# Will this change to a Trainium2 kernel pass its check?

The kernel runs 3 model parts in a row (bertb, ebf, cerebras) on the 8 cores of one Trainium2 chip. It is written with Tile and Bass and kept as a source tree under src/, which a build step joins into one file. The check builds it, runs it in the instruction-level simulator with the race detector on, and compares the outputs with a reference. The source before the change passes.

## The change

~~~diff
--- a/src/bertb/ffn.py
+++ b/src/bertb/ffn.py
@@ -15,9 +15,8 @@
     for name in ("recv", "x1T", "hidT"):
         k.nc.gpsimd.memset(k.t[name][:, :, LOC:], 0.0).then_inc(k.s.pool, 1)
     return n._replace(pool=n.pool + 4)
-def project(k, n):
+def residual(k):
     nc, s, t = k.nc, k.s, k.t
-    wo = [k.u[f"bertb_wo{h}"] for h in range(2)]
     nc.tensor.wait_ge(s.first["own"], 64)
     nc.tensor.wait_ge(s.first["rows0"], 32)
     nc.tensor.wait_ge(s.att["mx"], 2 * 16)
@@ -27,9 +26,12 @@
             part = slice(384 * b, 384 * b + 384)
             accumulate(nc, ps, [(t["ident"][0:rows, 0:m], t["own"][0:rows, i, part])], stop=False)
             accumulate(nc, ps, [(t["ones"][:, 0:m], t["rows0"][:, B_O + 384 * b : B_O + 384 * b + 384])], start=False, stop=False)
+def project(k, n):
+    nc, s, t = k.nc, k.s, k.t
+    wo = [k.u[f"bertb_wo{h}"] for h in range(2)]
     for w in wo:
         stream.arrived(nc.tensor, s, w)
-    warm(k, 1, 12)
+    warm(k, 5, 10)
     nc.tensor.wait_ge(s.rx["mix0a"], 16)
     nc.tensor.wait_ge(s.rx["mix0b"], 16)
     nc.tensor.wait_ge(s.pool, n.pool)
--- a/src/bertb/plan.py
+++ b/src/bertb/plan.py
@@ -41,7 +41,7 @@
         ("tmp1", [120, D], F32, 29952),
     ]
     return A.table(arena, A.WORK, A.END, first + over_xs + ffn)
-PE_PROJECT, PE_VEC, PE_ATTEND, PE_OUT, PE_NORM, PE_UP, PE_DOWN, PE_END = 0, 16, 19, 22, 24, 28, 52, 57
+PE_PROJECT, PE_ATTEND, PE_VEC, PE_OUT, PE_NORM, PE_UP, PE_DOWN, PE_END = 0, 16, 19, 22, 24, 28, 52, 57
 ATT = {"sc": 32, "mx": 32, "nm": 16, "rw": 16, "rc": 5, "st": 50, "ex": 50, "av": 50, "mv": 5}
 B_KQV, B_O, B_DOWN = 0, 576, 1344
 def units(ins):
--- /dev/null
+++ b/src/cerebras/fold.py
@@ -0,0 +1,47 @@
+from src.cerebras.plan import B_V
+from src.common import stream
+from src.common.mm import accumulate, cols
+from src.common.types import ALU
+from src.common.vec import column
+def bias_column(k, n):
+    b = column("cerebras_b_a")
+    k.nc.vector.tensor_copy(k.t["ba2"][:], k.t["vec"][:, b : b + 12]).then_inc(k.s.dve, 1)
+    return n._replace(dve=n.dve + 1)
+def keys_queries(k, n, bank):
+    nc, s, t = k.nc, k.s, k.t
+    nc.tensor.wait_ge(s.dve, n.dve)
+    for j, name in enumerate("qk"):
+        w = k.u[f"cerebras_{name}"]
+        stream.arrived(nc.tensor, s, w)
+        for a in range(2):
+            ps = k.arena.bank(bank, 128, 1, 2 * j + a)
+            op = accumulate(nc, ps, [(w.tensor[:, c, 128 * a : 128 * a + 128], t["ba2"][:, c : c + 1]) for c in range(12)])
+    op.then_inc(s.pe, 1)
+    nc.vector.wait_ge(s.pe, n.pe + 1)
+    bias = t["vec"][:, column("cerebras_b_q") : column("cerebras_b_k") + 2]
+    nc.vector.tensor_tensor(t["bqk2"][:], k.arena.bank(bank, 128, 4), bias, ALU.add).then_inc(s.dve, 1)
+    return n._replace(pe=n.pe + 1, dve=n.dve + 1)
+def values(k, n, bank):
+    nc, s, t = k.nc, k.s, k.t
+    w = k.u["cerebras_v"]
+    stream.arrived(nc.tensor, s, w)
+    row = k.arena.bank(bank, 1, 256)
+    accumulate(nc, row, [(t["ba2"][:, c : c + 1], w.tensor[:, c, :]) for c in range(12)]).then_inc(s.pe, 1)
+    nc.vector.wait_ge(s.first["row2"], 64)
+    nc.vector.wait_ge(s.pe, n.pe + 1)
+    b_v = t["rows2"][0:1, B_V : B_V + 256]
+    nc.vector.tensor_tensor(b_v, row, b_v, ALU.add).then_inc(s.dve, 1)
+    return n._replace(pe=n.pe + 1, dve=n.dve + 1)
+def weights(k, n, names, pe):
+    nc, s = k.nc, k.s
+    gain = cols(k.t["vec"], column("cerebras_g_a"), 12)
+    nc.vector.wait_ge(s.pe, pe)
+    for j, name in enumerate(names):
+        w, dve = k.u[f"cerebras_{name}"].tensor, n.dve + 12 * j
+        for c in range(6):
+            nc.vector.tensor_scalar(w[:, c], w[:, c], gain[c], None, ALU.mult).then_inc(s.dve, 1)
+        for c in range(6):
+            nc.vector.wait_ge(s.dve, dve + c + 1)
+            nc.vector.scalar_tensor_tensor(w[:, c], w[:, c + 6], gain[c + 6], w[:, c], ALU.mult, ALU.add).then_inc(s.dve, 1)
+    return n._replace(dve=n.dve + 12 * len(names))
+
--- a/src/cerebras/plan.py
+++ b/src/cerebras/plan.py
@@ -17,7 +17,9 @@
     return A.table(
         arena, A.WORK, A.END,
         [
-            ("hT", [128, 12, T], BF16, 0),
+            ("hx", [128, 6, T], BF16, 0),
+            ("ba2", [128, 12], BF16, 35488),
+            ("bqk2", [128, 4], F32, 35520),
             ("rows2", [128, 640], BF16, 9632),
             ("kc", [128, 2, T], BF16, 10912),
             ("qa2", [128, T], BF16, 11936),
@@ -50,7 +52,8 @@
         w = ins[f"cerebras_w_{name}"]
         a = w[:, bass.ds(pid % 2 * 256, 128)].rearrange("(k p) n -> p k n", p=128)
         b = w[:, 128:256].rearrange("(k p) n -> p k n", p=128)
-        out.append(Unit(f"cerebras_{name}", [128, 12, 256], [((heads, heads, slice(0, 128)), a), ((heads, heads, slice(128, 256)), b)], PE_PROJECT + 2 * i + 2))
+        parts = [((heads, heads, slice(0, 128)), a), ((heads, heads, slice(128, 256)), b)]
+        out.append(Unit(f"cerebras_{name}", [128, 12, 256], parts, PE_PROJECT + 2 * i + 2))
     rows = lambda name: ins[f"cerebras_w_{name}"][:, :].rearrange("(k p) n -> p k n", p=128)
     out.append(Unit("cerebras_o", [128, 12, COLS], by_chunks(rows("o"), 6), PE_NORM))
     for b in range(2):
--- a/src/cerebras/project.py
+++ b/src/cerebras/project.py
@@ -1,55 +1,42 @@
 from src.cerebras.config import SCALE, T
 from src.cerebras.plan import B_V
-from src.common import stream
 from src.common.mm import accumulate, cols, warm
 from src.common.types import ACT, ALU
-from src.common.vec import column
-def gains(k, n):
-    nc, s, t = k.nc, k.s, k.t
-    gain, bias = cols(t["vec"], column("cerebras_g_a"), 12), cols(t["vec"], column("cerebras_b_a"), 12)
-    nc.vector.wait_ge(s.rx["hand"], 16)
-    nc.scalar.wait_ge(s.rx["hand"], 16)
-    for c in range(12):
-        src = t["hand_all"][:, :, c % 6, :]
-        dst = t["hT"][:, c, :].rearrange("p (r q) -> p r q", r=8)
-        if c % 2:
-            nc.scalar.activation(out=dst, in_=src, func=ACT.Identity, bias=bias[c], scale=gain[c]).then_inc(s.act, 1)
-        else:
-            nc.vector.tensor_scalar(dst, src, gain[c], bias[c], ALU.mult, ALU.add).then_inc(s.dve, 1)
-    return n._replace(dve=n.dve + 6, act=n.act + 6)
-def transposed(k, n, name, bank):
-    nc, s, t = k.nc, k.s, k.t
-    w = k.u[f"cerebras_{name}"]
-    stream.arrived(nc.tensor, s, w)
+def transposed(k, name, bank):
+    w = k.u[f"cerebras_{name}"].tensor
     for a in range(2):
-        accumulate(nc, k.arena.bank(bank + a, 128, T), [(w.tensor[:, c, 128 * a : 128 * a + 128], t["hT"][:, c, :]) for c in range(12)]).then_inc(s.pe, 1)
+        pairs = [(w[:, c, 128 * a : 128 * a + 128], k.t["hand_all"][:, :, c, :]) for c in range(6)]
+        accumulate(k.nc, k.arena.bank(bank + a, 128, T), pairs).then_inc(k.s.pe, 1)
 def emit(k, n):
     nc, s, t = k.nc, k.s, k.t
-    warm(k, 7, 14)
+    bias = cols(t["bqk2"], 0, 4)
     nc.tensor.wait_ge(s.dve, n.dve)
     nc.tensor.wait_ge(s.act, n.act)
-    bk, bq = cols(t["vec"], column("cerebras_b_k"), 2), cols(t["vec"], column("cerebras_b_q"), 2)
-    transposed(k, n, "k", 1)
+    warm(k, 7, 10)
+    nc.tensor.wait_ge(s.rx["hand"], 16)
+    transposed(k, "k", 1)
+    nc.vector.wait_ge(s.rx["hand"], 16)
+    dst = t["hx"][:].rearrange("p c (r q) -> p c r q", r=8)
+    nc.vector.tensor_copy(dst, t["hand_all"][:].rearrange("p r c q -> p c r q")).then_inc(s.dve, 1)
     nc.vector.wait_ge(s.pe, n.pe + 1)
-    nc.vector.tensor_scalar(t["kc"][:, 0, :], k.arena.bank(1, 128, T), bk[0], None, ALU.add).then_inc(s.dve, 1)
+    nc.vector.tensor_scalar(t["kc"][:, 0, :], k.arena.bank(1, 128, T), bias[2], None, ALU.add).then_inc(s.dve, 1)
     nc.scalar.wait_ge(s.pe, n.pe + 2)
-    nc.scalar.activation(out=t["kc"][:, 1, :], in_=k.arena.bank(2, 128, T), func=ACT.Identity, bias=bk[1]).then_inc(s.act, 1)
-    transposed(k, n, "q", 3)
+    nc.scalar.activation(out=t["kc"][:, 1, :], in_=k.arena.bank(2, 128, T), func=ACT.Identity, bias=bias[3]).then_inc(s.act, 1)
+    transposed(k, "q", 3)
     nc.vector.wait_ge(s.pe, n.pe + 4)
-    nc.vector.tensor_scalar(t["qa2"][:], k.arena.bank(3, 128, T), bq[0], SCALE, ALU.add, ALU.mult).then_inc(s.dve, 1)
-    nc.vector.tensor_scalar(t["qb_raw"][:], k.arena.bank(4, 128, T), bq[1], SCALE, ALU.add, ALU.mult).then_inc(s.dve, 1)
-    nc.vector.wait_ge(s.dve, n.dve + 3)
+    nc.vector.tensor_scalar(t["qa2"][:], k.arena.bank(3, 128, T), bias[0], SCALE, ALU.add, ALU.mult).then_inc(s.dve, 1)
+    nc.vector.tensor_scalar(t["qb_raw"][:], k.arena.bank(4, 128, T), bias[1], SCALE, ALU.add, ALU.mult).then_inc(s.dve, 1)
+    nc.vector.wait_ge(s.dve, n.dve + 4)
     nc.vector.tensor_scalar(t["qb2"][:], t["qb_raw"][:, 0:128], t["par"][:, 1:2], None, ALU.mult).then_inc(s.dve, 1)
-    nc.vector.wait_ge(s.dve, n.dve + 4)
+    nc.vector.wait_ge(s.dve, n.dve + 5)
     nc.vector.scalar_tensor_tensor(t["qb2"][:], t["qb_raw"][:, 128:256], t["par"][:, 0:1], t["qb2"][:], ALU.mult, ALU.add).then_inc(s.dve, 1)
+    nc.tensor.wait_ge(s.dve, n.dve + 1)
     w = k.u["cerebras_v"]
-    stream.arrived(nc.tensor, s, w)
-    nc.tensor.wait_ge(s.first["row2"], 64)
     for i in range(2):
         ps = k.arena.bank(5 + i, 128, T)
         accumulate(nc, ps, [(t["ones"][:, 0:128], t["rows2"][:, B_V : B_V + 256])], stop=False)
-        accumulate(nc, ps, [(t["hT"][:, c, 128 * i : 128 * i + 128], w.tensor[:, c, :]) for c in range(12)], start=False).then_inc(s.pe, 1)
+        accumulate(nc, ps, [(t["hx"][:, c, 128 * i : 128 * i + 128], w.tensor[:, c, :]) for c in range(6)], start=False).then_inc(s.pe, 1)
         nc.scalar.wait_ge(s.pe, n.pe + 5 + i)
         nc.scalar.copy(t["vc"][:, i, :], ps).then_inc(s.act, 1)
-    return n._replace(pe=n.pe + 6, dve=n.dve + 5, act=n.act + 3)
+    return n._replace(pe=n.pe + 6, dve=n.dve + 6, act=n.act + 3)
 
--- a/src/ebf/hand.py
+++ b/src/ebf/hand.py
@@ -1,7 +1,7 @@
 from src.common import exchange, norm
-from src.common.mm import halves, warm
+from src.common.mm import halves
 from src.ebf.config import EPS
-def emit(k, n):
+def norm_rows(k, n):
     nc, s, t = k.nc, k.s, k.t
     m, x = 32, t["y1"][0:32, :]
     nc.gpsimd.wait_ge(s.tx, 96)
@@ -12,14 +12,18 @@
     nc.vector.wait_ge(s.act, n.act)
     norm.stats(nc, s, n.dve, n.pool, halves(x), t["stat"], m, 0, EPS, t["par"], shift=False)
     norm.apply(nc, s, n.dve + 3, n.pool + 2, t["xhat3"][:], x, t["stat"], m, 0)
-    warm(k, 1, 8)
-    nc.tensor.wait_ge(s.dve, n.dve + 4)
+    return n._replace(dve=n.dve + 4, pool=n.pool + 2)
+def send(k, n, dve):
+    nc, s, t = k.nc, k.s, k.t
+    m = 32
+    nc.tensor.wait_ge(s.dve, dve)
     for c in range(6):
         op = nc.tensor.transpose(k.arena.bank16(0, 128, m, m * c), t["xhat3"][:, 128 * c : 128 * c + 128], t["ident"][0:m, 0:m])
     op.then_inc(s.pe, 1)
     nc.vector.wait_ge(s.pe, n.pe + 1)
     nc.vector.tensor_copy(t["hand_own"][:].rearrange("p c q -> p (c q)"), k.arena.bank16(0, 128, 6 * m)).then_inc(s.dve, 1)
-    nc.gpsimd.wait_ge(s.dve, n.dve + 5)
-    exchange.gather(k, t["hand_all"][:].rearrange("p r c q -> p r (c q)"), t["hand_own"][:].rearrange("p c q -> p (c q)"), "hand", "R p f -> S p R f")
-    return n._replace(dve=n.dve + 5, pool=n.pool + 2, pe=n.pe + 1)
+    nc.gpsimd.wait_ge(s.dve, n.dve + 1)
+    to, mine = t["hand_all"][:].rearrange("p r c q -> p r (c q)"), t["hand_own"][:].rearrange("p c q -> p (c q)")
+    exchange.gather(k, to, mine, "hand", "R p f -> S p R f")
+    return n._replace(dve=n.dve + 1, pe=n.pe + 1)
 
--- a/src/ebf/mlp.py
+++ b/src/ebf/mlp.py
@@ -1,5 +1,5 @@
 from src.common import norm, stream, transpose
-from src.common.mm import accumulate, cols, halves, pair, warm
+from src.common.mm import accumulate, cols, halves, pair
 from src.common.types import ACT
 from src.common.vec import column
 from src.ebf.config import D, EPS, OWN
@@ -12,8 +12,10 @@
     norm.apply(nc, s, n.dve + 3, n.pool + 2, halves(t["xhat2"][:]), x, t["stat"], OWN, 0)
     nc.scalar.wait_ge(s.dve, n.dve + 4)
     nc.scalar.copy(halves(t["x2"][:]), x).then_inc(s.act, 1)
-    warm(k, 2, 8)
-    nc.tensor.wait_ge(s.dve, n.dve + 4)
+    return n._replace(dve=n.dve + 4, pool=n.pool + 2, act=n.act + 1)
+def turn(k, n, dve):
+    nc, s, t = k.nc, k.s, k.t
+    nc.tensor.wait_ge(s.dve, dve)
     transpose.to_psum(nc, s, k.arena, t["xhat2"], t["ident"], OWN, (0, 1))
     outs = [t["h2T"][:, c, :] for c in range(6)]
     gain, bias = cols(t["vec"], column("ebf_g_m"), 6), cols(t["vec"], column("ebf_b_m"), 6)
@@ -21,11 +23,11 @@
     transpose.out_dve(nc, s, k.arena, outs, gain, bias, OWN, 0)
     nc.scalar.wait_ge(s.pe, n.pe + 2)
     transpose.out_act(nc, s, k.arena, outs, gain, bias, OWN, 1)
-    return n._replace(dve=n.dve + 7, pool=n.pool + 2, act=n.act + 4, pe=n.pe + 2)
-def up(k, n):
+    return n._replace(dve=n.dve + 3, act=n.act + 3, pe=n.pe + 2)
+def up(k, n, dve):
     nc, s, t = k.nc, k.s, k.t
     bias = cols(t["vec"], column("ebf_b_mup"), 12)
-    nc.tensor.wait_ge(s.dve, n.dve)
+    nc.tensor.wait_ge(s.dve, dve)
     nc.tensor.wait_ge(s.act, n.act)
     for h in range(12):
         w = k.u[f"ebf_up{h // 6}"]
--- a/src/ebf/plan.py
+++ b/src/ebf/plan.py
@@ -14,10 +14,10 @@
 PE_PROJECT = PE_ATTEND + 7
 PE_MERGE = PE_PROJECT + 8
 PE_NORM_M = PE_MERGE + 4
-PE_UP = PE_NORM_M + 2
+PE_UP = PE_NORM_M + 3
 PE_DOWN = PE_UP + 12
 PE_HAND = PE_DOWN + 1
-PE_END = PE_HAND + 1
+PE_END = PE_HAND + 2
 B_V, B_MERGE, B_DOWN = 0, 768, 1536
 PB = 1552
 def tensors(arena):
--- a/src/schedule.py
+++ b/src/schedule.py
@@ -2,6 +2,7 @@
 from src.bertb import attend, ffn, load, norms, output, project
 from src.bertb import plan as bertb_plan
 from src.cerebras import attend as cer_attend
+from src.cerebras import fold
 from src.cerebras import load as cer_load
 from src.cerebras import mlp as cer_mlp
 from src.cerebras import out as cer_out
@@ -53,18 +54,19 @@
     n = project.frames(k, n)
     n = project.emit(k, n)
     n = project.half_of_b(k, n)
-    n = vec.transpose(nc, s, n, k.arena, t["vec_rows"], t["ident"], t["vec"], 0)
-    n = taps.gate(k, n)
     n = attend.emit(k, n)
     n = attend.send_a(k, n)
     attend.send_b(k)
     n = ffn.pads(k, n)
     load.late_sync(k)
     ebf_load.rows(k, n.pool)
-    n = taps.merge(k, n)
+    ffn.residual(k)
+    n = vec.transpose(nc, s, n, k.arena, t["vec_rows"], t["ident"], t["vec"], 1)
     n = ffn.project(k, n)
     stream.load(nc, s, [u for u in k.u.values() if bertb_plan.PE_OUT < u.after <= ebf_plan.PE_ATTEND])
     n = norms.norm_a(k, n)
+    n = taps.gate(k, n)
+    n = taps.merge(k, n)
     before_up = n
     ffn.up(k, n)
     n = ffn.down(k, before_up)
@@ -87,18 +89,26 @@
     stream.load(k.nc, k.s, [u for u in k.u.values() if u.after > ebf_plan.PE_ATTEND])
     n = merge.project(k, n)
     n = merge.emit(k, n)
+    n = fold.bias_column(k, n)
     n = mlp.norm_m(k, n)
+    normed = n.dve
+    n = fold.keys_queries(k, n, 3)
+    n = mlp.turn(k, n, normed)
     before_up = n
-    mlp.up(k, n)
-    n = mlp.down(k, before_up)
-    n = hand.emit(k, n)
+    mlp.up(k, n, n.dve)
+    n = fold.weights(k, n, "kq", ebf_plan.PE_NORM_M + 1)
+    n = mlp.down(k, before_up._replace(dve=n.dve))
+    n = hand.norm_rows(k, n)
+    normed = n.dve
+    n = fold.values(k, n, 1)
+    n = hand.send(k, n, normed)
+    n = fold.weights(k, n, "v", ebf_plan.PE_HAND + 1)
     ebf_output.send(k, n)
     exchange.collect(k, "out0", output.SENDS)
     return n
 def cerebras(k, n, pid):
     n = cer_load.masks(k, n)
     cer_load.residual(k, pid)
-    n = cer_project.gains(k, n)
     n = cer_project.emit(k, n)
     n = cer_attend.emit(k, n)
     n = cer_out.emit(k, n)
~~~

## Review

The diff reorders calls in src/schedule.py: vec.transpose moves after attend and takes bank 1 instead of 0, and taps.gate and taps.merge move behind norms.norm_a. The question is what order the unchanged schedule has around these calls.

~~~text
$ cat -n src/schedule.py | sed -n '24,103p'
24	        arena = A.Arena(nc, stack)
25	        t = consts.tensors(arena) | bertb_plan.tensors(arena) | ebf_plan.tensors(arena) | cer_plan.tensors(arena)
26	        shapes = {"y0": [1280, 768], "y1": [768, 768], "y1_all": [256, 768], "xpad": [264, 768], "pbpad": [12, ebf_plan.PB]}
27	        dram = {name: nc.dram_tensor(f"{name}_rows", shape, BF16) for name, shape in shapes.items()}
28	        pid = nc.sync.partition_id()
29	        units = stream.place(arena, bertb_plan.units(ins) + ebf_plan.units(ins, dram["pbpad"], pid) + cer_plan.units(ins, pid))
30	        k = Kernel(nc, sems.alloc(tc), t, units, arena, ins, dram)
31	        done = {(k.s.done, 1): [dram["y0"][:]], (k.s.done, 2): [dram["y1"][:]], (k.s.done, 3): [t["y2_all0"][:]]}
32	        rest = [x[:] for name, x in t.items() if name != "y2_all0"] + [u.tensor[:] for u in units.values()]
33	        done[k.s.done, 4] = rest + [arena.psum[:]] + [dram[x][:] for x in ("y1_all", "xpad", "pbpad")]
34	        with tc.tile_critical(name="stack", done=done):
35	            n = bertb(k, pid)
36	            n = ebf(k, n, pid)
37	            cerebras(k, n, pid)
38	        store(tc, outs, dram, t)
39	def bertb(k, pid):
40	    nc, s, t = k.nc, k.s, k.t
41	    n = Counts()
42	    consts.load_id(nc, s, t)
43	    load.first_act(k)
44	    load.first_sync(k)
45	    n = consts.emit(nc, s, n, t)
46	    load.first_pool(k)
47	    load.rows_sync(k)
48	    load.own_sync(k, pid)
49	    vec.load(nc, s, k.ins, t["vec_rows"])
50	    cer_load.columns(k, pid)
51	    ebf_load.position_bias(k)
52	    stream.load(nc, s, [u for u in k.u.values() if u.after <= bertb_plan.PE_OUT])
53	    n = project.frames(k, n)
54	    n = project.emit(k, n)
55	    n = project.half_of_b(k, n)
56	    n = vec.transpose(nc, s, n, k.arena, t["vec_rows"], t["ident"], t["vec"], 0)
57	    n = taps.gate(k, n)
58	    n = attend.emit(k, n)
59	    n = attend.send_a(k, n)
60	    attend.send_b(k)
61	    n = ffn.pads(k, n)
62	    load.late_sync(k)
63	    ebf_load.rows(k, n.pool)
64	    n = taps.merge(k, n)
65	    n = ffn.project(k, n)
66	    stream.load(nc, s, [u for u in k.u.values() if bertb_plan.PE_OUT < u.after <= ebf_plan.PE_ATTEND])
67	    n = norms.norm_a(k, n)
68	    before_up = n
69	    ffn.up(k, n)
70	    n = ffn.down(k, before_up)
71	    n = norms.norm_m1(k, n, bertb_plan.PE_END - 1)
72	    return taps.select(k, n)
73	def ebf(k, n, pid):
74	    n = norm_in.emit(k, n)
75	    n = ebf_project.keys(k, n)
76	    n = ebf_project.values(k, n)
77	    ebf_project.send(k, n)
78	    n = norms.norm_m0(k, n, bertb_plan.PE_END)
79	    output.send(k, n)
80	    n = gate.up(k, n)
81	    n = ebf_project.queries(k, n)
82	    n = gate.scale(k, n)
83	    n = taps.late_pads(k, n)
84	    n = ebf_attend.emit(k, n)
85	    n = cer_load.zero(k, n)
86	    cer_load.rows(k, n, pid)
87	    stream.load(k.nc, k.s, [u for u in k.u.values() if u.after > ebf_plan.PE_ATTEND])
88	    n = merge.project(k, n)
89	    n = merge.emit(k, n)
90	    n = mlp.norm_m(k, n)
91	    before_up = n
92	    mlp.up(k, n)
93	    n = mlp.down(k, before_up)
94	    n = hand.emit(k, n)
95	    ebf_output.send(k, n)
96	    exchange.collect(k, "out0", output.SENDS)
97	    return n
98	def cerebras(k, n, pid):
99	    n = cer_load.masks(k, n)
100	    cer_load.residual(k, pid)
101	    n = cer_project.gains(k, n)
102	    n = cer_project.emit(k, n)
103	    n = cer_attend.emit(k, n)
~~~

The unchanged schedule calls vec.transpose with bank 0 at line 56, before attend.emit, and norms.norm_a runs at line 67. The diff keeps the name vec.transpose but passes bank 1 after ffn.residual. The question is which banks the function in src/common/vec.py writes, which engines it uses and what each of them waits for.

~~~text
$ cat -n src/common/vec.py | sed -n '1,45p'
1	from concourse import bass
2	COLUMNS = [
3	    ("bertb_b_up", 24), ("ebf_g_a", 6), ("ebf_b_a", 6), ("ebf_g_g", 6), ("ebf_b_g", 6), ("ebf_b_q", 6), ("ebf_b_k", 6),
4	    ("ebf_b_in", 24), ("ebf_b_o", 6), ("ebf_b_out", 6), ("bertb_g_a", 6), ("bertb_b_a", 6), ("ebf_g_m", 6), ("ebf_b_m", 6), (None, 8),
5	    ("ebf_g_s", 12), ("ebf_b_s", 12), ("ebf_taps", 84), ("ebf_b_mup", 12), (None, 8),
6	    ("ebf_merge_taps", 36), ("cerebras_g_a", 12), ("cerebras_b_a", 12), ("cerebras_g_m", 12), ("cerebras_b_m", 12),
7	    ("cerebras_b_q", 2), ("cerebras_b_k", 2), ("cerebras_b_up", 6), (None, 34),
8	]
9	BY_CORE = ("cerebras_b_q", "cerebras_b_k")
10	N_DMA = sum(name is not None for name, _ in COLUMNS) - len(BY_CORE)
11	def column(name):
12	    c = 0
13	    for other, n in COLUMNS:
14	        if other == name:
15	            return c
16	        c += n
17	    raise KeyError(name)
18	def load(nc, s, ins, rows):
19	    nc.sync.wait_ge(s.dve, 2)
20	    for name, n in COLUMNS:
21	        if name and name not in BY_CORE:
22	            c = column(name)
23	            nc.sync.dma_start(out=rows[c % 128 : c % 128 + n, c // 128, :], in_=bass.AP(ins[name], 0, [[128, n], [1, 128]])).then_inc(
24	                s.first["vec"], 16
25	            )
26	def transpose(nc, s, n, arena, rows, ident, vec, bank):
27	    nc.tensor.wait_ge(s.first["vec"], 16 * N_DMA)
28	    nc.tensor.wait_ge(s.first["vec2"], 64)
29	    for i in range(3):
30	        nc.tensor.transpose(arena.bank16(bank, 128, 128, 128 * i), rows[:, i, :], ident[:]).then_inc(s.pe, 1)
31	    nc.vector.wait_ge(s.pe, n.pe + 3)
32	    nc.vector.tensor_copy(vec[:], arena.bank16(bank, 128, 384)).then_inc(s.dve, 1)
33	    return n._replace(pe=n.pe + 3, dve=n.dve + 1)
~~~

Lines 29-32 show vec.transpose writing PSUM of the given bank from the tensor engine, with no wait for earlier readers of that bank, then a vector copy to vec. The diff puts it between ffn.residual, which leaves accumulations open, and ffn.project. The question is which banks the residual rows occupy in src/bertb/ffn.py and which counts ffn.project, ffn.up and ffn.down wait for.

~~~text
$ cat -n src/bertb/ffn.py | sed -n '1,80p'
1	from src.bertb.config import LOC, WIDE
2	from src.bertb.plan import B_DOWN, B_O
3	from src.common import stream
4	from src.common.mm import accumulate, pair, warm
5	from src.common.types import ACT
6	from src.common.vec import column
7	COLS = (slice(0, 64), slice(64, WIDE))
8	ORDER = (1, 0)
9	def halves(k, i, bank):
10	    if i:
11	        return [pair(k.arena, bank, 128)[:, b] for b in range(2)]
12	    return [k.arena.bank(bank, 64, 384, row0=64 * b) for b in range(2)]
13	def pads(k, n):
14	    k.nc.gpsimd.memset(k.t["rows1"][:], 0.0).then_inc(k.s.pool, 1)
15	    for name in ("recv", "x1T", "hidT"):
16	        k.nc.gpsimd.memset(k.t[name][:, :, LOC:], 0.0).then_inc(k.s.pool, 1)
17	    return n._replace(pool=n.pool + 4)
18	def project(k, n):
19	    nc, s, t = k.nc, k.s, k.t
20	    wo = [k.u[f"bertb_wo{h}"] for h in range(2)]
21	    nc.tensor.wait_ge(s.first["own"], 64)
22	    nc.tensor.wait_ge(s.first["rows0"], 32)
23	    nc.tensor.wait_ge(s.att["mx"], 2 * 16)
24	    for i in ORDER:
25	        rows, m = ((64, 64), (120, 128))[i]
26	        for b, ps in enumerate(halves(k, i, 2 * i)):
27	            part = slice(384 * b, 384 * b + 384)
28	            accumulate(nc, ps, [(t["ident"][0:rows, 0:m], t["own"][0:rows, i, part])], stop=False)
29	            accumulate(nc, ps, [(t["ones"][:, 0:m], t["rows0"][:, B_O + 384 * b : B_O + 384 * b + 384])], start=False, stop=False)
30	    for w in wo:
31	        stream.arrived(nc.tensor, s, w)
32	    warm(k, 1, 12)
33	    nc.tensor.wait_ge(s.rx["mix0a"], 16)
34	    nc.tensor.wait_ge(s.rx["mix0b"], 16)
35	    nc.tensor.wait_ge(s.pool, n.pool)
36	    for i in ORDER:
37	        for r in range(8):
38	            for b, ps in enumerate(halves(k, i, 2 * i)):
39	                w = wo[r % 2].tensor[:, r // 2, 384 * b : 384 * b + 384]
40	                op = accumulate(nc, ps, [(t["recv"][:, r, COLS[i]], w)], start=False, stop=r == 7)
41	        op.then_inc(s.pe, 1)
42	    return n._replace(pe=n.pe + 2)
43	def up(k, n):
44	    nc, s, t = k.nc, k.s, k.t
45	    nc.tensor.wait_ge(s.dve, n.dve)
46	    nc.tensor.wait_ge(s.act, n.act)
47	    for h in range(24):
48	        w = k.u[f"bertb_up{h // 6}"]
49	        if h % 6 == 0:
50	            stream.arrived(nc.tensor, s, w)
51	        ps, free = k.arena.bank(h % 4, 128, LOC), (s.act, n.act + h - 3) if h >= 4 else None
52	        weights = lambda c: w.tensor[:, c, 128 * (h % 6) : 128 * (h % 6) + 128]
53	        accumulate(nc, ps, [(weights(c), t["x1T"][:, c, 0:LOC]) for c in range(6)], after=free).then_inc(s.pe, 1)
54	        nc.scalar.wait_ge(s.pe, n.pe + h + 1)
55	        bias = t["vec"][:, column("bertb_b_up") + h : column("bertb_b_up") + h + 1]
56	        nc.scalar.activation(out=t["hidT"][:, h, 0:LOC], in_=ps, func=ACT.Gelu_apprx_tanh, bias=bias).then_inc(s.act, 1)
57	    return n._replace(pe=n.pe + 24, act=n.act + 24)
58	def down(k, n):
59	    nc, s, t = k.nc, k.s, k.t
60	    for i in ORDER:
61	        m = (64, 128)[i]
62	        for b, ps in enumerate(halves(k, i, 4 + 2 * i)):
63	            bias = t["rows0"][:, B_DOWN + 384 * b : B_DOWN + 384 * b + 384]
64	            accumulate(nc, ps, [(t["ones"][:, 0:m], bias)], stop=False)
65	            for c in range(3):
66	                accumulate(nc, ps[:, 128 * c : 128 * c + 128], [(t["x1T"][:, 3 * b + c, COLS[i]], t["ident"][:])], start=False, stop=False)
67	    for h in range(24):
68	        w = k.u[f"bertb_down{h // 6}"]
69	        if h % 6 == 0:
70	            stream.arrived(nc.tensor, s, w)
71	        nc.tensor.wait_ge(s.act, n.act + h + 1)
72	        for i in ORDER:
73	            for b, ps in enumerate(halves(k, i, 4 + 2 * i)):
74	                op = accumulate(nc, ps, [(t["hidT"][:, h, COLS[i]], w.tensor[:, h % 6, 384 * b : 384 * b + 384])], start=False, stop=h == 23)
75	            if h == 23 or (h % 6 == 5 and i == ORDER[1]):
76	                op.then_inc(s.pe, 1)
77	    return n._replace(pe=n.pe + 29, act=n.act + 24)
~~~

Line 9-12 and 26 of ffn.py put the residual rows in bank 0 and the pair from bank 2; warm at line 32 names bank 1, which the diff moves to 5. Hazards named: vec_rows bytes reused before the later transpose, bank 1 still read by attention, PE counts that release units, ba2, bqk2 and hx overlapping live tiles, and weights changed in place while read. The question is how bertb/plan.py places its tiles and units.

~~~text
$ cat -n src/bertb/plan.py | sed -n '1,78p'
1	from concourse import bass
2	from src.bertb.config import D, HALF, LOC, T, WIDE
3	from src.common import arena as A
4	from src.common.stream import Unit, by_chunks
5	from src.common.types import BF16, F32
6	PAD = T + 8
7	def tensors(arena):
8	    first = [
9	        ("xs", [128, 10, D], BF16, 0),
10	        ("xT", [128, 6, PAD], BF16, 15360),
11	        ("wkqv", [128, 3, 6, 192], BF16, 30816),
12	        ("ka", [128, T], BF16, 42336),
13	        ("kb", [128, T], BF16, 44896),
14	        ("qa", [128, T], BF16, 47456),
15	        ("qbn", [64, PAD], BF16, 50016),
16	        ("qb", [128, 8 * HALF], BF16, 52608),
17	        ("vab", [128, 10, 2, 128], BF16, 54080),
18	        ("recv", [128, 8, WIDE], BF16, 59200),
19	        ("rows0", [128, 2112], BF16, 62272),
20	        ("own", [120, 2, D], BF16, 67136),
21	        ("gm_bm", [120, 2, D], BF16, 70208),
22	        ("pm", [128, 8], F32, 73280),
23	        ("nm", [128, 16], BF16, 73312),
24	        ("y0a", [128, 384], BF16, 73568),
25	        ("y0b", [120, D], BF16, 75104),
26	    ]
27	    over_xs = [
28	        ("pt", [128, 4, 512], BF16, 0),
29	        ("mixa", [64, PAD], BF16, 4096),
30	        ("send", [128, 8, LOC], BF16, 6688),
31	        ("rinv", [64, 512], F32, 9632),
32	        ("kept", [64, 2, 480], F32, 11680),
33	    ]
34	    ffn = [
35	        ("zhat0", [128, 384], BF16, 15392),
36	        ("zhat1", [120, D], BF16, 16896),
37	        ("x1T", [128, 6, WIDE], BF16, 18432),
38	        ("hidT", [128, 24, WIDE], BF16, 20736),
39	        ("tmp0", [128, 384], F32, 15392),
40	        ("gm_bm0", [128, 2, 384], BF16, 33024),
41	        ("tmp1", [120, D], F32, 29952),
42	    ]
43	    return A.table(arena, A.WORK, A.END, first + over_xs + ffn)
44	PE_PROJECT, PE_VEC, PE_ATTEND, PE_OUT, PE_NORM, PE_UP, PE_DOWN, PE_END = 0, 16, 19, 22, 24, 28, 52, 57
45	ATT = {"sc": 32, "mx": 32, "nm": 16, "rw": 16, "rc": 5, "st": 50, "ex": 50, "av": 50, "mv": 5}
46	B_KQV, B_O, B_DOWN = 0, 576, 1344
47	def units(ins):
48	    wo, up, down = ins["bertb_w_o"], ins["bertb_w_up"], ins["bertb_w_down"]
49	    lo, hi = slice(0, 64), slice(64, 128)
50	    out = []
51	    for h in range(2):
52	        a = bass.AP(wo, 128 * h * D, [[D, 64], [192 * D, 4], [1, D]])
53	        b = bass.AP(wo, 64 * D, [[D, 64], [192 * D, 4], [1, D]])
54	        out.append(Unit(f"bertb_wo{h}", [128, 4, D], [(lo, a), (hi, b)], PE_NORM))
55	    for b in range(4):
56	        src = up[:, 768 * b : 768 * b + 768].rearrange("(k p) n -> p k n", p=128)
57	        out.append(Unit(f"bertb_up{b}", [128, 6, 768], by_chunks(src, 3), PE_UP + 6 * b + 6))
58	    for b in range(4):
59	        src = down[768 * b : 768 * b + 768, :].rearrange("(k p) n -> p k n", p=128)
60	        out.append(Unit(f"bertb_down{b}", [128, 6, D], by_chunks(src, 3), PE_DOWN + b + 1 + b // 3))
61	    return out
~~~

The bertb table shows that PE_ATTEND and PE_VEC swap with both steps counting three, and it holds neither vec_rows nor vec. The unit bounds printed here rest on PE_NORM, PE_UP and PE_DOWN, unchanged. The question is where src/ebf/plan.py, another hunk of the diff, places tiles that may be live beside ba2 at 35488 and bqk2 at 35520, and beside hx at 0, and how its PE counts go.

~~~text
$ cat -n src/ebf/plan.py | sed -n '1,76p'
1	from concourse import bass
2	from src.bertb import plan as before
3	from src.common import arena as A
4	from src.common.stream import Unit, by_chunks
5	from src.common.types import BF16, F32
6	from src.ebf.config import D, LOC, MID, OWN
7	PE_NORM = before.PE_END
8	PE_KEYS = PE_NORM + 2
9	PE_VALUES = PE_KEYS + 6
10	PE_GATE = PE_VALUES + 2
11	PE_QUERIES = PE_GATE + 26
12	PE_SCALE = PE_QUERIES + 6
13	PE_ATTEND = PE_SCALE + 1
14	PE_PROJECT = PE_ATTEND + 7
15	PE_MERGE = PE_PROJECT + 8
16	PE_NORM_M = PE_MERGE + 4
17	PE_UP = PE_NORM_M + 2
18	PE_DOWN = PE_UP + 12
19	PE_HAND = PE_DOWN + 1
20	PE_END = PE_HAND + 1
21	B_V, B_MERGE, B_DOWN = 0, 768, 1536
22	PB = 1552
23	def tensors(arena):
24	    diagonals = A.table(arena, A.DIAG, A.WORK, [("dg7", [128, 12, 7, 128], BF16, 0), ("dg3", [128, 12, 3, 128], BF16, 21504)])
25	    return diagonals | A.table(
26	        arena, A.WORK, A.END,
27	        [
28	            ("rows1", [128, 2304], BF16, 0),
29	            ("mixn", [128, D], BF16, 4608),
30	            ("mixT1", [128, 6, LOC], BF16, 6144),
31	            ("aT", [128, 12, LOC], BF16, 9632),
32	            ("uT", [128, 12, LOC], BF16, 12512),
33	            ("cT", [128, 12, LOC], BF16, 15392),
34	            ("sq", [128, 12, LOC], BF16, 18272),
35	            ("mean_g", [128, LOC], F32, 21152),
36	            ("var_g", [LOC, 2], F32, 21632),
37	            ("diag_g", [LOC, LOC], F32, 27840),
38	            ("gated", [128, 12, MID], BF16, 22112),
39	            ("pairT", [128, 12, MID], BF16, 24576),
40	            ("mT", [128, 12, 128], BF16, 15392),
41	            ("ones_f", [128, 128], F32, 27328),
42	            ("prob", [128, 2, D], BF16, 29344),
43	            ("probT", [128, 2, 6, 128], BF16, 32416),
44	            ("key_all", [128, 8, 6, OWN], BF16, 35648),
45	            ("value_all", [128, 6, D], BF16, 44864),
46	            ("xhat", [LOC, D], BF16, 54080),
47	            ("haT", [128, 6, LOC], BF16, 55616),
48	            ("hgT", [128, 6, LOC], BF16, 57056),
49	            ("key_own", [128, 6, OWN], BF16, 58496),
50	            ("value_own", [OWN, D], BF16, 59648),
51	            ("qT", [128, 6, 128], BF16, 61184),
52	            ("x2", [OWN, D], BF16, 65792),
53	            ("xhat2", [OWN, D], BF16, 67328),
54	            ("h2T", [128, 6, OWN], BF16, 68864),
55	            ("hid1T", [128, 12, 128], BF16, 18464),
56	            ("y1", [OWN, D], BF16, 61184),
57	            ("hand_all", [128, 8, 6, 32], BF16, 62720),
58	            ("max_sum", [LOC, 24], F32, 28320),
59	            ("sel", [LOC, 128], BF16, 27040),
60	            ("ha_own", [128, 6, 128], BF16, 68672),
61	            ("xhat3", [32, D], BF16, 54080),
62	            ("hand_own", [128, 6, 32], BF16, 58496),
63	        ],
64	    )
65	def units(ins, pbpad, pid):
66	    w = lambda name, c0, c1: ins[f"ebf_w_{name}"][:, c0:c1].rearrange("(k p) n -> p k n", p=128)
67	    rows = lambda name, r0, r1: ins[f"ebf_w_{name}"][r0:r1, :].rearrange("(k p) n -> p k n", p=128)
68	    out = [
69	        Unit("ebf_k", [128, 6, D], by_chunks(w("k", 0, D), 3), PE_VALUES),
70	        Unit("ebf_v", [128, 6, D], by_chunks(w("v", 0, D), 3), PE_GATE),
71	    ]
72	    for b, done in ((2, 6), (3, 12), (0, 19), (1, 26)):
73	        out.append(Unit(f"ebf_in{b}", [128, 6, D], by_chunks(w("in", D * b, D * b + D), 3), PE_GATE + done))
74	    out.append(Unit("ebf_q", [128, 6, D], by_chunks(w("q", 0, D), 3), PE_SCALE))
75	    for b in range(2):
76	        window = lambda q: bass.AP(pbpad, pid * -32 + (736 - 256 * (2 - q) + 6 * b * PB), [[1, 40], [PB, 6], [1, D]])
~~~

The ebf table shows probT ending at 32416 plus 3072, which is 35488, and key_all starting at 35648, so ba2 and bqk2 fall in the gap; hx is over rows1. In the changed schedule ffn.project and then norms.norm_a (line 67 before the change) follow the moved vec copy. The question is whether the engines that read vec in src/bertb/norms.py are ordered behind that copy, and which banks the stage uses.

~~~text
$ cat -n src/bertb/norms.py | sed -n '1,60p'
1	from src.bertb.config import EPS
2	from src.common import norm, transpose
3	from src.common.mm import cols, halves, pair, warm
4	from src.common.types import ALU
5	from src.common.vec import column
6	def stats0(k, n, ps, shift):
7	    nc, s, stat = k.nc, k.s, k.t["stat"]
8	    nc.vector.bn_stats(out=stat[:, 0:6], in_=ps).then_inc(s.dve, 1)
9	    nc.vector.wait_ge(s.dve, n.dve + 1)
10	    nc.vector.tensor_copy(stat[0:64, 6:12], stat[64:128, 0:6]).then_inc(s.dve, 1)
11	    nc.vector.wait_ge(s.dve, n.dve + 2)
12	    two = stat[0:64, 0:12].rearrange("p (a b) -> p a b", a=2)
13	    nc.vector.bn_aggr(out=stat[0:64, norm.MEAN : norm.VAR + 1], in_=two).then_inc(s.dve, 1)
14	    norm.rstd(nc, s, n.dve + 3, n.pool, stat, 64, 0, EPS, k.t["par"])
15	    if shift:
16	        norm.shift_op(nc, s, n.pool + 2, stat, 64, 0)
17	    nc.vector.wait_ge(s.pool, n.pool + 2 + shift)
18	    last = norm.SHIFT if shift else norm.RSTD
19	    nc.vector.tensor_copy(stat[64:128, norm.MEAN : last + 1], stat[0:64, norm.MEAN : last + 1]).then_inc(s.dve, 1)
20	def norm_a(k, n):
21	    nc, s, t = k.nc, k.s, k.t
22	    gain, bias = cols(t["vec"], column("bertb_g_a"), 6), cols(t["vec"], column("bertb_b_a"), 6)
23	    x1, x0 = pair(k.arena, 2, 120), k.arena.bank(0, 128, 384)
24	    nc.vector.wait_ge(s.pe, n.pe - 1)
25	    norm.stats(nc, s, n.dve, n.pool, x1, t["stat"], 120, 16, EPS, t["par"], shift=False)
26	    norm.apply(nc, s, n.dve + 3, n.pool + 2, halves(t["zhat1"][:]), x1, t["stat"], 120, 16)
27	    nc.vector.wait_ge(s.pe, n.pe)
28	    stats0(k, n._replace(dve=n.dve + 4, pool=n.pool + 2), x0, True)
29	    nc.scalar.wait_ge(s.dve, n.dve + 8)
30	    norm.normalize(nc, s, t["zhat0"][:], x0, t["stat"], 128, 0)
31	    warm(k, 1, 5)
32	    nc.tensor.wait_ge(s.dve, n.dve + 4)
33	    transpose.to_psum(nc, s, k.arena, t["zhat1"], t["ident"], 120, (4, 5))
34	    outs = [t["x1T"][:, c, 64:184] for c in range(6)]
35	    nc.vector.wait_ge(s.pe, n.pe + 1)
36	    transpose.out_dve(nc, s, k.arena, outs, gain, bias, 120, 4)
37	    nc.scalar.wait_ge(s.pe, n.pe + 2)
38	    transpose.out_act(nc, s, k.arena, outs, gain, bias, 120, 5)
39	    warm(k, 1, 7)
40	    nc.tensor.wait_ge(s.act, n.act + 1)
41	    for c in range(3):
42	        op = nc.tensor.transpose(k.arena.bank16(6 + c // 2, 128, 128, 128 * (c % 2)), t["zhat0"][:, 128 * c : 128 * c + 128], t["ident"][:])
43	        if c:
44	            op.then_inc(s.pe, 1)
45	    for b in range(2):
46	        nc.vector.wait_ge(s.pe, n.pe + 3 + b)
47	        for c in ((0, 1), (2,))[b]:
48	            for half in range(2):
49	                src = k.arena.bank16(6 + b, 128, 64, 128 * (c % 2) + 64 * half)
50	                chunk = c + 3 * half
51	                nc.vector.tensor_scalar(t["x1T"][:, chunk, 0:64], src, gain[chunk], bias[chunk], ALU.mult, ALU.add).then_inc(s.dve, 1)
52	    return n._replace(dve=n.dve + 17, pool=n.pool + 5, act=n.act + 4, pe=n.pe + 4)
53	def norm_m1(k, n, pe):
54	    nc, s, t = k.nc, k.s, k.t
55	    ps = pair(k.arena, 6, 120)
56	    nc.vector.wait_ge(s.first["bcast"], 32)
57	    nc.vector.wait_ge(s.pe, pe)
58	    norm.stats(nc, s, n.dve, n.pool, ps, t["stat"], 120, 16, EPS, t["par"], shift=False)
59	    nc.vector.wait_ge(s.dve, n.dve + 3)
60	    scale(k, n._replace(dve=n.dve + 3, pool=n.pool + 2), halves(t["tmp1"][:]), ps, halves(t["gm_bm"][:, 0, :]), t["stat"][0:120, 16:32])
~~~

Norms.py lines 32 to 38 order the vec readers: the scalar reads follow s.pe n.pe + 2, and the tensor engine first waits on s.dve n.dve + 4. But warm at line 31 names bank 1 ahead of that wait, and the moved copy reads bank 1. The question is which columns of its bank warm writes in src/common/mm.py, and whether warm waits for anything.

~~~text
$ cat -n src/common/mm.py | sed -n '1,50p'
1	def accumulate(nc, out, pairs, start=True, stop=True, after=None):
2	    for i, (lhsT, rhs) in enumerate(pairs):
3	        op = nc.tensor.matmul(out, lhsT, rhs, start=start and i == 0, stop=stop and i == len(pairs) - 1)
4	        if after and i == 0:
5	            op.wait_op(after[0], after[1], "sem-ge")
6	    return op
7	def warm(k, bank, n):
8	    for _ in range(n):
9	        k.nc.tensor.matmul(k.arena.bank(bank, 128, 512), k.t["ident"][:], k.t["ones"][:], start=True, stop=True)
10	def pair(arena, bank, m):
11	    return arena.bank(bank, m, 1024).rearrange("p (b x) -> p b x", b=2)[:, :, 0:384]
12	def halves(ap):
13	    return ap.rearrange("p (b x) -> p b x", b=2)
14	def cols(vec, first, n):
15	    return [vec[:, first + i : first + i + 1] for i in range(n)]
~~~

Mm.py lines 7 to 9 show that warm fills all 512 columns of its bank with no wait. So norms.py line 31 overwrites the bank 1 bytes that vec.py line 32 copies, unless something between orders them. Attention stands before both. The question is which banks and waits the attention in src/bertb/attend.py uses, since banks 1 and 5 now take new writers and its sends feed mix0a and mix0b.

~~~text
$ grep -rnE 'bank|wait_ge|wait_op|att\[|def |exchange|s\.rx|then_inc' src/bertb/attend.py
4:from src.common import exchange
11:def units(c):
14:def unit0(c):
16:def mix_bank(c):
18:def score(k, c, u, half):
22:    banks = k.arena.bank(2 * (j % 2), m, 1024).rearrange("p (b x) -> p b x", b=2)
25:        after = (att["mx"], j - 1) if j >= 2 and b == 0 else None
26:        op = accumulate(nc, banks[:, b, 0:320], [(k.t[f"q{head}"][:, q : q + m], k.t[f"k{head}"][:, key : key + 320])], after=after)
27:    op.then_inc(att["sc"], 1)
28:    nc.vector.wait_ge(att["sc"], j + 1)
29:    nc.vector.tensor_reduce(k.t["pm"][0:m, j % 8 : j % 8 + 1], banks[:, :, 0:320], AX.XY, ALU.max).then_inc(att["mx"], 1)
30:def negate(k, c, u):
33:    nc.vector.wait_ge(att["mx"], 2 * g + 2)
35:        nc.vector.wait_ge(att["rw"], g - 7)
36:    nc.vector.tensor_reduce(k.t["nm"][0:m, g % 8 : g % 8 + 1], k.t["pm"][0:m, 2 * g % 8 : 2 * g % 8 + 2], AX.X, ALU.max, negate=True).then_inc(att["nm"], 1)
37:def turn(k, c, u):
40:    nc.tensor.wait_ge(att["nm"], g + 1)
42:        nc.tensor.wait_ge(att["mv"], c - 1)
43:    row = k.arena.bank(mix_bank(c), 1, m, 128 * u, row0=64)
44:    nc.tensor.matmul(row, k.t["nm"][0:m, g % 8 : g % 8 + 1], k.t["ident"][0:m, 0:m], start=True, stop=True).then_inc(att["rw"], 1)
45:def row_copy(k, c):
47:    k.nc.scalar.wait_ge(k.s.att["rw"], unit0(c + 1))
48:    k.nc.scalar.copy(k.t[f"q{head}"][64:65, q0 : q0 + nq], k.arena.bank(mix_bank(c), 1, nq, row0=64)).then_inc(k.s.att["rc"], 1)
49:def turned(k, c, i):
54:        nc.tensor.wait_ge(att["rc"], c + 1)
56:    accumulate(nc, k.arena.bank(4 + e % 2, 128, nq), [(keys, queries)], after=(att["ex"], e - 1) if e >= 2 else None).then_inc(att["st"], 1)
57:def exponential(k, c, i):
60:    nc.scalar.wait_ge(att["st"], e + 1)
62:        nc.scalar.wait_ge(att["av"], e - RING + 1)
63:    nc.scalar.activation(out=k.t["pt"][:, e % RING, 0:nq], in_=k.arena.bank(4 + e % 2, 128, nq), func=ACT.Exp).then_inc(att["ex"], 1)
64:def product(k, c, i):
70:        nc, k.arena.bank(mix_bank(c), 128, nq), [(values, exps)], start=i == 0, stop=i == N_KEY - 1, after=(att["ex"], e + 1)
71:    ).then_inc(att["av"], 1)
72:def inverse(k, n, c):
75:    nc.scalar.wait_ge(att["av"], N_KEY * (c + 1))
77:        nc.scalar.wait_ge(att["mv"], c)
78:    nc.scalar.activation(out=t["rinv"][:, 0:nq], in_=k.arena.bank(mix_bank(c), 64, nq, row0=64), func=ACT.Ln).then_inc(s.act, 1)
79:    nc.scalar.wait_ge(s.act, n.act + 2 * c + 1)
80:    nc.scalar.activation(out=t["rinv"][:, 0:nq], in_=t["rinv"][:, 0:nq], func=ACT.Exp, scale=-1.0).then_inc(s.act, 1)
81:def mix(k, n, c):
(66 lines in all)
~~~

Attend.py line 29 frees banks 0 to 3 through att mx, and lines 63 and 70 put the tensor engine behind each exponential of banks 4 and 5; mix0a and mix0b waits were not among those lines. So bank 1 against line 31 of norms.py, met in the diff's moved copy, stays open. The question is whether the detector in docs judges by ordering or by overlap in time, PSUM included.

~~~text
$ grep -rnE '[Rr]ace|happens.before|vector clock' docs
(library or docs, not printed)
~~~

The lines from docs did not show how the detector judges; SKILL.md line 168 points to the Tile page for kernels that race or hang. The question is what lib/concourse says of the race detector's rule and of PSUM accesses.

~~~text
$ grep -rnE 'race_detect|RaceDetect|[Dd]ata race|race condition|race detector' lib/concourse
(library or docs, not printed)
~~~

Race_detector.pyi line 75, among 161 hits, names a sender's clock, so ordering likely decides, but the rule for PSUM was not shown. Bank 1 also takes the output of fold.values, and bank 3 that of keys_queries, in the ebf part of the diff. The question is which banks src/ebf/mlp.py writes and reads, and whether mlp.up touches s.dve, which the diff's counts assume unchanged.

~~~text
$ cat -n src/ebf/mlp.py | sed -n '1,70p'
1	from src.common import norm, stream, transpose
2	from src.common.mm import accumulate, cols, halves, pair, warm
3	from src.common.types import ACT
4	from src.common.vec import column
5	from src.ebf.config import D, EPS, OWN
6	from src.ebf.plan import B_DOWN
7	def norm_m(k, n):
8	    nc, s, t = k.nc, k.s, k.t
9	    x = pair(k.arena, 4, OWN)
10	    nc.vector.wait_ge(s.pe, n.pe)
11	    norm.stats(nc, s, n.dve, n.pool, x, t["stat"], OWN, 0, EPS, t["par"], shift=False)
12	    norm.apply(nc, s, n.dve + 3, n.pool + 2, halves(t["xhat2"][:]), x, t["stat"], OWN, 0)
13	    nc.scalar.wait_ge(s.dve, n.dve + 4)
14	    nc.scalar.copy(halves(t["x2"][:]), x).then_inc(s.act, 1)
15	    warm(k, 2, 8)
16	    nc.tensor.wait_ge(s.dve, n.dve + 4)
17	    transpose.to_psum(nc, s, k.arena, t["xhat2"], t["ident"], OWN, (0, 1))
18	    outs = [t["h2T"][:, c, :] for c in range(6)]
19	    gain, bias = cols(t["vec"], column("ebf_g_m"), 6), cols(t["vec"], column("ebf_b_m"), 6)
20	    nc.vector.wait_ge(s.pe, n.pe + 1)
21	    transpose.out_dve(nc, s, k.arena, outs, gain, bias, OWN, 0)
22	    nc.scalar.wait_ge(s.pe, n.pe + 2)
23	    transpose.out_act(nc, s, k.arena, outs, gain, bias, OWN, 1)
24	    return n._replace(dve=n.dve + 7, pool=n.pool + 2, act=n.act + 4, pe=n.pe + 2)
25	def up(k, n):
26	    nc, s, t = k.nc, k.s, k.t
27	    bias = cols(t["vec"], column("ebf_b_mup"), 12)
28	    nc.tensor.wait_ge(s.dve, n.dve)
29	    nc.tensor.wait_ge(s.act, n.act)
30	    for h in range(12):
31	        w = k.u[f"ebf_up{h // 6}"]
32	        if h % 6 == 0:
33	            stream.arrived(nc.tensor, s, w)
34	        ps, free = k.arena.bank(h % 4, 128, OWN), (s.act, n.act + h - 3) if h >= 4 else None
35	        weights = lambda c: w.tensor[:, c, 128 * (h % 6) : 128 * (h % 6) + 128]
36	        accumulate(nc, ps, [(weights(c), t["h2T"][:, c, :]) for c in range(6)], after=free).then_inc(s.pe, 1)
37	        nc.scalar.wait_ge(s.pe, n.pe + h + 1)
38	        nc.scalar.activation(out=t["hid1T"][:, h, 0:OWN], in_=ps, func=ACT.Silu, bias=bias[h]).then_inc(s.act, 1)
39	    return n._replace(pe=n.pe + 12, act=n.act + 12)
40	def down(k, n):
41	    nc, s, t = k.nc, k.s, k.t
42	    for b in range(2):
43	        ps = pair(k.arena, 6, 128)[:, b]
44	        part = slice(384 * b, 384 * b + 384)
45	        accumulate(nc, ps, [(t["ident"][0:OWN, :], t["x2"][:, part])], stop=False)
46	        accumulate(nc, ps, [(t["ones"][:, 0:128], t["rows1"][:, B_DOWN + 384 * b : B_DOWN + 384 * b + 384])], start=False, stop=False)
47	    for h in range(12):
48	        w = k.u[f"ebf_down{h // 6}"]
49	        if h % 6 == 0:
50	            stream.arrived(nc.tensor, s, w)
51	        nc.tensor.wait_ge(s.act, n.act + h + 1)
52	        for b in range(2):
53	            op = accumulate(nc, pair(k.arena, 6, 128)[:, b], [(t["hid1T"][:, h, :], w.tensor[:, h % 6, 384 * b : 384 * b + 384])], start=False, stop=h == 11)
54	    op.then_inc(s.pe, 1)
55	    n = n._replace(pe=n.pe + 12, act=n.act + 12)
56	    nc.vector.wait_ge(s.pe, n.pe + 1)
57	    nc.vector.tensor_copy(t["y1"][:, 0:384], pair(k.arena, 6, OWN)[:, 0]).then_inc(s.dve, 1)
58	    nc.scalar.wait_ge(s.pe, n.pe + 1)
59	    nc.scalar.copy(t["y1"][:, 384:], pair(k.arena, 6, OWN)[:, 1]).then_inc(s.act, 1)
60	    return n._replace(pe=n.pe + 1, dve=n.dve + 1, act=n.act + 1)
~~~

Mlp.py lines 34 and 51 put every bank 1 reading by the scalar engine before fold.values, and mlp.up has no s.dve increment there, so those counts hold. The hazard of bank 1 in norms.py line 31 remains; ffn.py lines 33 and 34 wait on mix0a and mix0b first. The question is how the mix step in src/bertb/attend.py and the start of its emit stand to the vec copy.

~~~text
$ cat -n src/bertb/attend.py | sed -n '64,140p'
64	def product(k, c, i):
65	    nc, att = k.nc, k.s.att
66	    head, _, nq = CHUNKS[c]
67	    e = N_KEY * c + i
68	    values, exps = k.t["vab"][:, i, "ab".index(head), :], k.t["pt"][:, e % RING, 0:nq]
69	    accumulate(
70	        nc, k.arena.bank(mix_bank(c), 128, nq), [(values, exps)], start=i == 0, stop=i == N_KEY - 1, after=(att["ex"], e + 1)
71	    ).then_inc(att["av"], 1)
72	def inverse(k, n, c):
73	    nc, s, att, t = k.nc, k.s, k.s.att, k.t
74	    nq = CHUNKS[c][2]
75	    nc.scalar.wait_ge(att["av"], N_KEY * (c + 1))
76	    if c:
77	        nc.scalar.wait_ge(att["mv"], c)
78	    nc.scalar.activation(out=t["rinv"][:, 0:nq], in_=k.arena.bank(mix_bank(c), 64, nq, row0=64), func=ACT.Ln).then_inc(s.act, 1)
79	    nc.scalar.wait_ge(s.act, n.act + 2 * c + 1)
80	    nc.scalar.activation(out=t["rinv"][:, 0:nq], in_=t["rinv"][:, 0:nq], func=ACT.Exp, scale=-1.0).then_inc(s.act, 1)
81	def mix(k, n, c):
82	    nc, s, att, t = k.nc, k.s, k.s.att, k.t
83	    head, q0, nq = CHUNKS[c]
84	    num, rinv = k.arena.bank(mix_bank(c), 64, nq), t["rinv"][:, 0:nq]
85	    nc.vector.wait_ge(s.act, n.act + 2 * c + 2)
86	    if head == "a":
87	        nc.vector.tensor_tensor(t["mixa"][:, q0 : q0 + nq], num, rinv, ALU.mult).then_inc(att["mv"], 1)
88	        return
89	    dve = n.dve + 2 * (c - 3)
90	    for half in range(2):
91	        nc.vector.tensor_scalar(t["kept"][:, half, 0:nq], rinv, t["par"][0:64, 1 - half : 2 - half], None, ALU.mult).then_inc(s.dve, 1)
92	    for half in range(2):
93	        nc.vector.wait_ge(s.dve, dve + 1 + half)
94	        out = t["send"][64:128]
95	        if q0 == 0:
96	            out, by = out[:, :, 32 * half : 32 * half + 32], lambda ap: ap.rearrange("p (r q) -> p r q", r=8)
97	        else:
98	            out = out[:, :, 64:].rearrange("p r (g q) -> p g r q", g=3)[:, :, :, 20 * half : 20 * half + 20]
99	            by = lambda ap: ap.rearrange("p (g r q) -> p g r q", g=3, r=8)
100	        op = nc.vector.tensor_tensor(out, by(num), by(t["kept"][:, half, 0:nq]), ALU.mult)
101	    op.then_inc(att["mv"], 1)
102	HALVES = [(c, u, half) for c in range(len(CHUNKS)) for u in range(len(units(c))) for half in range(2)]
103	EARLY = 8
104	def step(j):
105	    return (j - EARLY) * 27 // 20 if j < 28 else 2 * j - 28
106	def ahead(c, i):
107	    out = [(score, *HALVES[j]) for j in range(EARLY, len(HALVES)) if step(j) == N_KEY * c + i]
108	    if i >= 8 and c + 1 < len(CHUNKS):
109	        u = len(units(c + 1))
110	        out += [(turn, c + 1, j) for j in range(u) if (j == u - 1) == (i == 9)]
111	    return out
112	def run(k, item):
113	    item[0](k, *item[1:])
114	    if item[0] is score and item[3] == 1:
115	        negate(k, *item[1:3])
116	def emit(k, n):
117	    nc, s = k.nc, k.s
118	    nc.tensor.wait_ge(s.act, n.act)
119	    nc.tensor.wait_ge(s.dve, n.dve)
120	    nc.tensor.wait_ge(s.pool, 12)
121	    nc.scalar.preload_act_table_set("natural_log_exp_and_others")
122	    nc.scalar.wait_ge(s.pe, n.pe)
123	    nc.vector.wait_ge(s.pe, n.pe)
124	    nc.vector.memset(k.t["mixa"][:, T:], 0.0)
125	    for c in range(3):
126	        for half in HALVES[2 * c : 2 * c + 2]:
127	            run(k, (score, *half))
128	        project.values(k, n, c)
129	    turn(k, 0, 0)
130	    turn(k, 0, 1)
131	    row_copy(k, 0)
132	    for half in HALVES[6:EARLY]:
133	        run(k, (score, *half))
134	    nc.tensor.wait_ge(s.act, n.act + 3)
135	    n = n._replace(pe=n.pe + 3, act=n.act + 3)
136	    for c in range(len(CHUNKS)):
137	        turned(k, c, 0)
138	        turned(k, c, 1)
139	        for i in range(N_KEY):
140	            exponential(k, c, i)
~~~

The attention lines 81 to 101 count mv before the moved vec copy in vector program order; line 116 onward shows the start of emit, and the bodies of send_a and send_b were not shown. No line read orders norms.py line 31 behind the copy of vec.py line 32. The question is whether the check reports that pair of accesses to bank 1.

## Verdict

1. The change moves vec.transpose behind attention into bank 1, moves taps later, and folds the cerebras gains into k, q and v.
2. Before, the copy stood ahead of attend.emit, whose tensor wait on s.dve (attend.py 119) covered it, and it used bank 0.
3. Now ffn.residual holds bank 0 and the pair from bank 2 (ffn.py 9-12, 24-29). Its wait on att mx frees bank 1 of the scores (attend.py 22-29), so the transposes are safe. Warm on bank 5 is covered too: products wait for each exponential (attend.py 70).
4. The vector copy reads bank 1 (vec.py 31-32). The tensor engine then passes ffn.project, which waits for weights, mix0a, mix0b and the earlier pool count (ffn.py 30-35), with no s.dve wait. Norms.py 31 next warms bank 1, all 512 columns (mm.py 7-9); the s.dve wait stands only at norms.py 32. The mix sends likely wait for mv, which precedes the copy.
5. Readers of vec in norm_a are ordered (norms.py 32-38). ba2 and bqk2 fit between probT's end, 32416 + 3072 = 35488, and key_all at 35648. Mlp.py 34 and 51 clear bank 1 for fold.values.
6. Open: merge's bank 3 readers, taps' memory, rounding, the detector's rule for PSUM. Step 4 weighs most: likely a data race on bank 1.

Forecast: data race.

## The check

~~~text
tile_stack_bertb_ebf_cerebras.py: 43 modules, 2032 lines
E   concourse.bass_interp.WorkerRaceCondition: Worker process crashed during simulation: 1 (exit code 1), 2 (exit code 1), 3 (exit code 1), 4 (exit code 1), 5 (exit code 1), 6 (exit code 1), 7 (exit code 1), 8 (exit code 1)
E   Worker 1 raised bass_rust.PsumBankConflict: PSUM bank conflict (core 0): PE WRITE(psum) and the earlier DVE READ(psum) both use PSUM bank 1, partitions 0-31, and nothing orders them: the earlier instruction is DVE instruction #95 and engine PE is only synchronized with DVE instructions through #94. Two engines may not access one 2048-byte PSUM bank within the same 32-partition quadrant at the same time, reads included and whether or not their bytes overlap (here partitions 0-127 on DVE and 0-127 on PE): the bank is one single-ported RAM per partition and the hardware does not arbitrate. On trn2 the NEFF runs to completion and NRT reports TRAINIUM_NC_ERROR_TYPE_PSUM_COLLISION (NRT_EXEC_COMPLETED_WITH_ERR, code 1004), a colliding read can return corrupted data and a colliding Activation or DVE write is mostly dropped; measured for every pairing of a PE write, an Activation read or write and a DVE read or write in one block, clean across quadrants and across banks. Order the two with a semaphore wait, or put them on different banks. (neuron-cc's scheduler fences such pairs, in a pas
E   Prior Instruction I-1180 : DVE TensorCopy wait:S[pe]>=22 out=[dt.float32@timed_kernel/vec_97_set:[[384, 128], [1, 384]]] in=[dt.bfloat16@psum_set+1024:[[8192, 128], [1, 384]]]  update:S[dve]++1 layer=timed_kernel
E   Current Instruction I-1326 :  PE Matmult out=[dt.float32@psum_set+512:[[4096, 128], [1, 512]]] in=[dt.bfloat16@timed_kernel/ones_96_set:[[512, 128], [1, 512]], dt.bfloat16@timed_kernel/ident_94_set:[[128, 128], [1, 128]]] start_tensor_calc=True stop_tensor_calc=True tile_size=(128, 128) tile_position=(0, 0)  layer=timed_kernel
E   Prior READ AP: PhysicalAccessPattern(ap=[[8192, 128], [1, 384]], offset=1024, dtype=dt.bfloat16, dynamic_ap_info=None, memref='psum', memsetref='psum_set', shape_register=None, bass_ap=None)
E   Current WRITE AP: PhysicalAccessPattern(ap=[[4096, 128], [1, 512]], offset=512, dtype=dt.float32, dynamic_ap_info=None, memref='psum', memsetref='psum_set', shape_register=None, bass_ap=None)
E   Prior Instruction Traceback:
E     File "test_sim_stack_bertb_ebf_cerebras.py", line 1161, in test_tile_stack_bertb_ebf_cerebras
E       _rtest()
E     File "test_sim_stack_bertb_ebf_cerebras.py", line 867, in test_tile_stack_bertb_ebf_cerebras
E       _ret = tile_stack_bertb_ebf_cerebras_kernel(tc, ins, outs)
E     File "src/main.py:15, in tile_stack_bertb_ebf_cerebras_kernel
E       schedule__run(tc, ins, outs)
E     File "src/schedule.py:36, in schedule__run
E       n = schedule__bertb(k, pid)
E     File "src/schedule.py:64, in schedule__bertb
E       n = common_vec__transpose(nc, s, n, k.arena, t["vec_rows"], t["ident"], t["vec"], 1)
E     File "src/common/vec.py:32, in common_vec__transpose
E       nc.vector.tensor_copy(vec[:], arena.bank16(bank, 128, 384)).then_inc(s.dve, 1)
E   Current Instruction Traceback:
E     File "test_sim_stack_bertb_ebf_cerebras.py", line 1161, in test_tile_stack_bertb_ebf_cerebras
E       _rtest()
E     File "test_sim_stack_bertb_ebf_cerebras.py", line 867, in test_tile_stack_bertb_ebf_cerebras
E       _ret = tile_stack_bertb_ebf_cerebras_kernel(tc, ins, outs)
E     File "src/main.py:15, in tile_stack_bertb_ebf_cerebras_kernel
E       schedule__run(tc, ins, outs)
E     File "src/schedule.py:36, in schedule__run
E       n = schedule__bertb(k, pid)
E     File "src/schedule.py:67, in schedule__bertb
E       n = bertb_norms__norm_a(k, n)
E     File "src/bertb/norms.py:31, in bertb_norms__norm_a
E       common_mm__warm(k, 1, 5)
E     File "src/common/mm.py:9, in common_mm__warm
E       k.nc.tensor.matmul(k.arena.bank(bank, 128, 512), k.t["ident"][:], k.t["ones"][:], start=True, stop=True)
E   (The other workers' errors are in this exception's `raised`, and on stderr.)
1 failed
~~~

## Finding the cause

The check reports a PSUM bank conflict on bank 1: the tensor engine's warm of norms.py line 31 against the vector copy of vec.py line 32, unordered, as traced. A free bank for that warm would cure it without a new wait. The question is where warm is called in src, and with which banks.

~~~text
$ grep -rnE 'warm\(k, ' src
src/ebf/norm_in.py:11:    warm(k, 5, 16)
src/common/mm.py:7:def warm(k, bank, n):
src/cerebras/mlp.py:22:        warm(k, 1, (14, 6)[i])
src/cerebras/mlp.py:80:    warm(k, 2, (8, 4)[i])
src/cerebras/project.py:15:    warm(k, 7, 10)
src/cerebras/out.py:14:    warm(k, 7, 8)
src/bertb/ffn.py:34:    warm(k, 5, 10)
src/bertb/norms.py:31:    warm(k, 1, 5)
src/bertb/norms.py:39:    warm(k, 1, 7)
~~~

The list shows warm at norms.py lines 31 and 39 on bank 1, and line 31 differs in its number. Bank 5 is taken before it by ffn.py line 34 and after it by the transposes of norms.py line 33, both on the tensor engine. Does the check pass when line 31 warms bank 5?

The message names PSUM bank 1: the vector copy of vec.py line 32, DVE instruction 95, and the warm matmul of norms.py line 31, while the tensor engine is ordered with DVE through 94. The change calls vec.transpose with bank 1 after ffn.residual. The tensor engine then runs ffn.project, whose printed waits hold no s.dve, and reaches warm(k, 1, 5) ahead of the s.dve wait of norms.py line 32. The change moved project's warm to bank 5 but left this one on bank 1. Bank 5 is free there: exponentials of banks 4 and 5 are awaited by the products (attend.py lines 63 and 70). The warm at line 39 stands behind line 32's wait.

~~~diff
--- a/src/bertb/norms.py
+++ b/src/bertb/norms.py
@@ -28,7 +28,7 @@
     stats0(k, n._replace(dve=n.dve + 4, pool=n.pool + 2), x0, True)
     nc.scalar.wait_ge(s.dve, n.dve + 8)
     norm.normalize(nc, s, t["zhat0"][:], x0, t["stat"], 128, 0)
-    warm(k, 1, 5)
+    warm(k, 5, 5)
     nc.tensor.wait_ge(s.dve, n.dve + 4)
     transpose.to_psum(nc, s, k.arena, t["zhat1"], t["ident"], 120, (4, 5))
     outs = [t["x1T"][:, c, 64:184] for c in range(6)]
~~~

The conflict on bank 1 should disappear, since no tensor write to that bank then stands between the copy and the s.dve wait. The check likely passes; what was left open, bank 3 after the merge stage, could still show a further fault.

~~~text
tile_stack_bertb_ebf_cerebras.py: 43 modules, 2032 lines
Relative error of output 0 in the simulator: 3.541e-03
Relative error of output 1 in the simulator: 5.658e-03
Relative error of output 2 in the simulator: 6.468e-03
1 passed
~~~

## Why

The change moves vec.transpose behind ffn.residual and gives it PSUM bank 1. Its vector copy into vec (src/common/vec.py line 32) reads that bank, while warm(k, 1, 5) at src/bertb/norms.py line 31 writes it from the tensor engine, one line ahead of that engine's s.dve wait. The check raised PsumBankConflict on bank 1, naming the copy as DVE instruction 95, with the tensor engine synchronized only through 94. Moving that one warm to bank 5 was the sole further edit, and the check then passed.

In these runs, reusing the copy's bank from the tensor engine ahead of an s.dve wait covering the copy failed; what held was reuse behind such a wait: the warm at norms.py line 39 in the passing version, the attention scores behind src/bertb/attend.py line 119 in the original.

Read before the verdict: src/schedule.py:24-103, src/common/vec.py:1-45, src/bertb/ffn.py:1-80, src/bertb/plan.py:1-78, src/ebf/plan.py:1-76, src/bertb/norms.py:1-60, src/common/mm.py:1-50, src/ebf/mlp.py:1-70, src/bertb/attend.py:64-140.
